# Will this change to a Trainium2 kernel pass its check?

The kernel runs 3 model parts in a row (qformer, siglip, santa) on the 8 cores of one Trainium2 chip. It is written with Tile and Bass and kept as a source tree under src/, which a build step joins into one file. The check builds it, runs it in the instruction-level simulator with the race detector on, and compares the outputs with a reference. The source before the change passes.

## The change

~~~diff
--- a/src/common/carry.py
+++ b/src/common/carry.py
@@ -16,6 +16,8 @@
             base = k.cols(name, at, n)[0:rows, :]
             a = s.dve.did(k.nc.vector.tensor_tensor(self.cols[0:rows, first : first + n], ps[0:rows, first : first + n], base, ALU.add))
         return a
+    def wide(self, n, width):
+        return self.cols[:, 0:n].unsqueeze(2).broadcast_to([128, n, width])
     def col(self, i, lo=0, hi=128):
         return self.cols[lo:hi, i : i + 1]
 
--- a/src/common/ffn.py
+++ b/src/common/ffn.py
@@ -6,10 +6,11 @@
     nc, pe, act = k.nc, s.pe, s.act
     ps = [k.arena.bank(banks[m])[0:n, 0:256] for m, n in enumerate(blocks)]
     marks = []
-    for part, (lo, hi) in enumerate(spans(x.cuts)):
+    for lo, hi in spans(x.cuts):
+        last = hi == x.cuts[-1]
         for m, n in enumerate(blocks):
-            ins = chain(nc, ps[m], [(w[:, j, 128 * m : 128 * m + n], x.block(j)) for j in range(lo, hi)], start=not part, stop=bool(part))
-            if part:
+            ins = chain(nc, ps[m], [(w[:, j, 128 * m : 128 * m + n], x.block(j)) for j in range(lo, hi)], start=lo == 0, stop=last)
+            if last:
                 a = pe.did(ins)
                 act.wait(a)
                 marks.append(act.did(nc.scalar.activation(hid[0:n, m, :], ps[m], ACT.Gelu_apprx_tanh, bias=bias(m))))
--- a/src/common/halves.py
+++ b/src/common/halves.py
@@ -7,7 +7,7 @@
         self.give = give or [put(f"{name}_give{i}", [128, hi - lo, width], BF) for i, (lo, hi) in enumerate(spans(cuts))]
         self.all = [put(f"{name}_all{i}", [128, 8, (hi - lo) * width], BF) for i, (lo, hi) in enumerate(spans(cuts))]
     def names(self):
-        return [f"{self.name}_{i}" for i in range(2)]
+        return [f"{self.name}_{i}" for i in range(len(self.all))]
     def part(self, j):
         return int(j >= self.cuts[1])
     def block(self, j):
--- a/src/common/setup.py
+++ b/src/common/setup.py
@@ -18,6 +18,9 @@
             sem = take()
             act.dma_start(out=view, in_=source).then_inc(sem, 16)
             s.counted(sem, 16, t)
+    k.act_pid = act.partition_id()
+    for t, view, source in qformer_load.value_weights(k, p):
+        k.stream.load(t, (view, source), queue=act)
     with Section(k, "setup") as s:
         k.pid = sp.partition_id()
         for i, (t, view, source) in enumerate(qformer_load.own_weights(k, p)):
@@ -32,9 +35,9 @@
         act.preload_act_table_set("natural_log_exp_and_others")
         c.fill(k, s)
         heads.zeros(k, s, p)
-        s.pool.settle()
-        s.pool.did(nc.gpsimd.memset(k.stack4.raw[:], 0.0))
-    k.act_pid = act.partition_id()
+        for stack in (k.stack3, k.stack4):
+            s.pool.settle()
+            s.pool.did(nc.gpsimd.memset(stack.raw[:], 0.0))
     qformer_load.memory(k, p, k.stream)
     qformer_load.norm_vectors(k, k.stack2)
     more_vectors(k, "vectors2", act, k.stack2)
--- a/src/common/vectors.py
+++ b/src/common/vectors.py
@@ -14,6 +14,11 @@
         assert self.used <= self.rows, name
         out = self.raw[r0 : r0 + step * (rows - 1) + 1 : step, start : start + width]
         self.parts.append((out, src.rearrange("(r w) -> r w", w=width)))
+    def reserve(self, name, n):
+        self.at[name] = (self.used, n)
+        self.used += n
+        assert self.used <= self.rows, name
+        return self.raw[self.used - n : self.used, :]
     def turn(self, k, s, bank):
         ps = k.arena.bank(bank, BF)[:, 0 : self.rows]
         a = s.pe.did(k.nc.tensor.transpose(ps, self.raw[:], k.consts.ident[0 : self.rows, 0 : self.rows]))
--- a/src/main.py
+++ b/src/main.py
@@ -4,7 +4,7 @@
     cols, rows, vec = (None, ALL), (ALL, None), (ALL,)
     spec = {"qformer_w_up": cols, "qformer_b_up": vec, "qformer_w_down": rows}
     pairs = ("core_a", "core_b")
-    spec |= {"qformer_mem": ("hbm", None), "qformer_w_ck": (None, pairs), "qformer_w_cv": (None, pairs), "qformer_b_ck": (pairs,), "qformer_b_cv": (pairs,)}
+    spec |= {"qformer_mem": ("hbm", None), "qformer_w_ck": (None, pairs), "qformer_w_cv": (None, pairs), "qformer_b_ck": (pairs,)}
     for n in ("q", "k", "v"):
         spec |= {"siglip_w_" + n: cols, "siglip_b_" + n: vec}
     past = (ALL, None, None, None)
--- a/src/qformer/layer.py
+++ b/src/qformer/layer.py
@@ -12,18 +12,19 @@
         inputs.turn_x(k, s, p)
     with Section(k, "q_self") as s:
         work = self_attention.project(k, s, p)
-        self_attention.run(k, s, p, work)
+        self_attention.run(k, s, p, work, lambda s: memory.turn(k, s, p, range(0, 1)))
     k.x.scatter("mix0", p.mix_got[0][:], p.mix_give[:])
 def first_out(k, p):
     with Section(k, "q_keys") as s:
-        memory.turn(k, s, p)
+        turned = memory.turn(k, s, p, range(1, 6))
         inputs.turn_own(k, s, p, 3, k.stack2.turn(k, s, 4))
-        memory.keys(k, s, p, 0, 4)
+        memory.keys(k, s, p, 0, 2, turned)
+        s.pe.wait(*turned.values())
     with Section(k, "q_out0") as s:
         ps, a = project(k, s, lambda c: p.w_o[:, c, :], lambda c: p.mix_got[0][:, c, :], 8, 6, 0)
         marks = []
-        fill = [lambda s: memory.keys(k, s, p, 4, 6), lambda s: memory.keys(k, s, p, 6, 8)]
-        fill += [lambda s: marks.append(memory.keys(k, s, p, 8, 11)), lambda s: memory.keys_out(k, s, p, 1, marks[0])]
+        fill = [lambda s: memory.keys(k, s, p, 2, 4), lambda s: memory.keys(k, s, p, 4, 7)]
+        fill += [lambda s: marks.append(memory.keys(k, s, p, 7, 11)), lambda s: memory.keys_out(k, s, p, 1, marks[0])]
         residual.close(k, s, p, ps, (a,), ("q_g_a", "q_b_a", None), fill)
         memory.keys_out(k, s, p, 0, marks[0])
     p.x[0].send(k)
@@ -34,8 +35,7 @@
         for give in p.v_give:
             s.hand(give, (s.act, s.act.n), (s.dve, s.dve.n))
         cross_attention.queries(k, s, p)
-        s.dve.wait(k.stack3.turn(k, s, 1))
-        s.dve.did(k.nc.vector.tensor_tensor(p.xb[:], p.xb[:], k.wide("q_b_co", 32), ALU.add))
+        k.stack3.turn(k, s, 0)
         warm(k, 6)
     k.x.within_pair("v", p.v, p.v_give)
 def cross_half(k, p):
@@ -43,13 +43,16 @@
         s.act.touch(k.attn.pT, k.attn.recip)
         s.dve.touch(k.attn.diag, k.attn.maxes, p.mix_give)
         cross_attention.run(k, s, p)
-        warm(k, 12)
+        warm(k, 7)
     k.x.scatter("mix1", p.mix_got[1][:], p.mix_give[:])
 def second_out(k, p):
     with Section(k, "q_out1") as s:
+        s.dve.wait(p.b_co.make(k, s, lambda c, j: p.w_co[:, c, 128 * j : 128 * j + 128], 8, "q_b_cv", [(0, 6, 128, "q_b_co", 0)], 3))
+        s.dve.did(k.nc.vector.tensor_tensor(p.xb[:], p.xb[:], p.b_co.wide(6, 32), ALU.add))
+        s.dve.settle()
         ps, a = project(k, s, lambda c: p.w_co[:, c, :], lambda c: p.mix_got[1][:, c, :], 8, 6, 0)
         residual.close(k, s, p, ps, (a,), ("q_g_c", "q_b_c", "q_b_down"), [lambda s: warm(k, 2), lambda s: warm(k, 3)])
-        p.b_up.make(k, s, lambda j, m: p.w_up[:, j, 128 * m : 128 * m + 128], 6, "q_b_c", [(0, 3, 128, "q_b_up", 0)], 3)
+        p.b_up.make(k, s, lambda j, m: p.w_up[:, j, 128 * m : 128 * m + 128], 6, "q_b_c", [(0, 3, 128, "q_b_up", 0)], 4)
         warm(k, 18)
         k.nc.scalar.preload_act_table_set("gelu_apprx_tanh_and_others")
     p.x[1].send(k)
--- a/src/qformer/load.py
+++ b/src/qformer/load.py
@@ -22,10 +22,15 @@
     for n in ("b_co", "g_c", "b_c", "b_down", "g_m", "b_m"):
         stack.add("q_" + n, k.ins["qformer_" + n][:], 6)
     stack.add("q_b_up", k.ins["qformer_b_up"][:], 3)
+    rows, src = stack.reserve("q_b_cv", 8), k.ins["qformer_b_cv"].rearrange("(i c) -> i c", c=192)
+    stack.parts += [(rows[0::2, :], src[:, 0:128]), (rows[1::2, 64:128], src[:, 128:192])]
+    return stack.parts
 def own_weights(k, p):
     own = own_columns(k.pid)
-    parts = [(t, t[:], blocks(k, n)[:, :, own]) for n, t in (("w_k", p.w_k), ("w_q", p.w_q), ("w_v", p.w_v))]
-    return [*parts, (p.row_v, p.row_v[:], k.ins["qformer_b_v"][own].unsqueeze(0))]
+    return [(t, t[:], blocks(k, n)[:, :, own]) for n, t in (("w_k", p.w_k), ("w_q", p.w_q))]
+def value_weights(k, p):
+    own = own_columns(k.act_pid)
+    return [(p.w_v, p.w_v[:], blocks(k, "w_v")[:, :, own]), (p.row_v, p.row_v[:], k.ins["qformer_b_v"][own].unsqueeze(0))]
 def memory(k, p, st):
     src = k.ins["qformer_mem"].rearrange("(t p) f -> p t f", p=128)
     for t, cols in zip(p.mem_nat, (slice(0, 768), slice(768, 1408))):
@@ -37,7 +42,6 @@
     out_weights(k, "w_o", p.w_o, st)
 def cross(k, p, st):
     st.load(p.w_cv, (p.w_cv[:], blocks(k, "w_cv")))
-    st.load(p.row_cv, (p.row_cv[:], k.ins["qformer_b_cv"][:].unsqueeze(0)))
     st.load(p.w_cq, (p.w_cq[:], blocks(k, "w_cq")[:, :, own_columns(k.pid)]))
 def out_weights(k, name, t, st):
     src = k.ins["qformer_" + name].rearrange("(j r) c -> r j c", r=192)
--- a/src/qformer/memory.py
+++ b/src/qformer/memory.py
@@ -4,24 +4,26 @@
 from src.qformer.plan import KEYS, TURN, VALUES
 ALU = mybir.AluOpType
 ACT = mybir.ActivationFunctionType
-def turn(k, s, p):
-    freed = []
-    for g, lo in enumerate(range(0, 11, 2)):
-        hi = min(lo + 2, 11)
+def turn(k, s, p, groups):
+    freed = {}
+    for g in groups:
+        lo, hi = 2 * g, min(2 * g + 2, 11)
         nat, first = (p.mem_nat[0], 0) if hi <= 6 else (p.mem_nat[1], 6)
-        if g >= len(TURN):
+        if g - len(TURN) in freed:
             s.pe.wait(freed[g - len(TURN)])
         views = [nat[:, t, 128 * (j - first) : 128 * (j - first) + 128] for j in range(lo, hi) for t in range(4)]
         ps, ins = turn_blocks(k, views, TURN[g % len(TURN)], 128)
         a = s.pe.did(ins)
-        line, copy = (s.dve, k.nc.vector.tensor_copy) if g % 2 else (s.act, k.nc.scalar.copy)
+        line, copy = (s.act, k.nc.scalar.copy) if g in (1, 3) else (s.dve, k.nc.vector.tensor_copy)
         line.wait(a)
-        freed.append(line.did(copy(p.memT[:, lo:hi, :].rearrange("p j (t r) -> p (j t) r", r=128), ps)))
-    s.pe.wait(*freed[-2:])
-    for bank, mark in zip(TURN, [*freed[4:6], *freed[2:4]]):
-        s.hand(bank, mark)
-def keys(k, s, p, lo, hi):
+        freed[g] = line.did(copy(p.memT[:, lo:hi, :].rearrange("p j (t r) -> p (j t) r", r=128), ps))
+        if g + len(TURN) not in groups:
+            s.hand(TURN[g % len(TURN)], freed[g])
+    return freed
+def keys(k, s, p, lo, hi, turned={}):
     for j in range(lo, hi):
+        if j % 2 == 0 and j // 2 in turned:
+            s.pe.wait(turned[j // 2])
         for h in range(2):
             ins = k.nc.tensor.matmul(k.arena.bank(KEYS[h]), lhsT=p.w_ck[:, j, 64 * h : 64 * h + 128], rhs=p.memT[:, j, :], start=j == 0, stop=j == 10)
     return s.pe.did(ins)
@@ -41,8 +43,7 @@
         ps = k.arena.bank(bank)[:, 0:384].rearrange("p (t c) -> p t c", c=192)
         for t in range(2):
             at = 128 * (2 * b + t)
-            chain(nc, ps[:, t, :], [(p.memT[:, j, at : at + 128], p.w_cv[:, j, :]) for j in range(11)], stop=False)
-            ins = nc.tensor.matmul(ps[:, t, :], lhsT=k.consts.ones[0:1, :], rhs=p.row_cv[:], start=False, stop=True)
+            ins = chain(nc, ps[:, t, :], [(p.memT[:, j, at : at + 128], p.w_cv[:, j, :]) for j in range(11)])
         a = s.pe.did(ins)
         line, copy = (s.dve, nc.vector.tensor_copy) if b else (s.act, nc.scalar.copy)
         line.wait(a)
--- a/src/qformer/plan.py
+++ b/src/qformer/plan.py
@@ -5,8 +5,8 @@
 SELF = Rings(rows=(0, 1), shifted=(2, 3), sums=(5,), outputs=(4,))
 CROSS = Rings(rows=(0, 1), shifted=(2, 3), sums=(5,), outputs=(4, 6))
 TURN = (6, 7, 0, 1)
-KEYS, VALUES = (6, 5), (0, 4)
-CUTS = (0, 3, 6)
+KEYS, VALUES = (6, 5), (4, 1)
+CUTS = (0, 6)
 class Plan:
     def __init__(self, m):
         p = m.early.put
@@ -25,9 +25,9 @@
         self.w_up = p("w_up", [128, 6, 384], BF)
         self.w_down = p("w_down", [128, 3, 768], BF)
         self.xT = p("xT", [128, 6, 256], BF)
-        self.row_v, self.row_cv = p("q_row_v", [1, 128], BF), p("q_row_cv", [1, 192], BF)
+        self.row_v = p("q_row_v", [1, 128], BF)
         self.masked_bias = p("masked_bias", [128, 2], F32)
-        self.b_cq, self.b_up = Carried(p, "c_b_cq", 1), Carried(p, "c_b_up", 3)
+        self.b_cq, self.b_up, self.b_co = Carried(p, "c_b_cq", 1), Carried(p, "c_b_up", 3), Carried(p, "c_b_co", 6)
         self.qz = p("qz", [128, 3, 128], BF)
         self.kT = p("kT", [128, 2, 512], BF)
         self.v = p("v", [128, 2, 4 * 128], BF)
--- a/src/qformer/self_attention.py
+++ b/src/qformer/self_attention.py
@@ -29,12 +29,13 @@
             act.wait(m)
             made.append(act.did(nc.scalar.copy(p.v_self[:], vps)))
     return keys, units, values, made
-def run(k, s, p, work):
+def run(k, s, p, work, beside):
     keys, units, values, made = work
     values(0)
     units = [(p.qz[:, u, :], p.kT_self[:], [keys, *units[u]]) for u in range(3)]
     groups = heads.whole(lambda t: p.v_self[:, t, :])
-    fill = [lambda s: None, lambda s: values(1)]
+    nothing = lambda s: None
+    fill = [nothing, lambda s: values(1), nothing, nothing, beside]
     a = attend(k, s, units, 2, (groups, made), SCALE, SELF, k.attn.views(3, 2), heads.finish(k, s, p), fill)
     s.hand(p.mix_give, a)
 
--- a/src/schedule.py
+++ b/src/schedule.py
@@ -38,7 +38,7 @@
         put = m.kept.put
         self.sems = {n: tc.alloc_semaphore("line_" + n) for n in ("pe", "act", "dve", "pool")}
         self.consts, self.norm, self.attn = Consts(self, put), Norm(put), Scratch(put)
-        self.stack, self.stack2, self.stack3, self.stack4 = (Stack(put, f"stack{i}", n) for i, n in enumerate((3, 21, 39, 100)))
+        self.stack, self.stack2, self.stack3, self.stack4 = (Stack(put, f"stack{i}", n) for i, n in enumerate((3, 21, 47, 100)))
         columns = Columns(self.stack, self.stack2, self.stack3, self.stack4)
         self.col, self.wide, self.cols, self.col16 = columns.col, columns.wide, columns.cols, columns.col16
         self.stream, self.warm = Stream(self), Warm(put, BF)
@@ -73,7 +73,7 @@
         more_vectors(k, "vectors3", k.nc.sync, k.stack3)
         qformer.first_out(k, p)
         qformer.cross_queries(k, p)
-        st.after(p.x[0].all[1])
+        st.after(p.x[0].all[-1])
         qformer_load.late(k, p, st)
         qformer_load.ffn_weights(k, p, st)
         qformer.cross_half(k, p)
@@ -82,7 +82,7 @@
         siglip_load.out_rest(k, st)
         santa_load.loads(k, t, st, ("w_k",))
         qformer.second_out(k, p)
-        st.after(p.x[1].all[1])
+        st.after(p.x[1].all[-1])
         siglip_load.loads(k, s, st)
         siglip_load.up_rest(k, s, st)
         qformer.ffn(k, p)
~~~

## Review

The new keys routine waits only on groups found in the dictionary turned, and group 0 is outside range(1, 6), so bank 6 at j 0 is a first suspect. In what order do the sections run?

~~~text
$ cat -n src/schedule.py | sed -n '1,80p'
1	from src.common.arena import BF, Arena
2	from src.common.attend import Scratch
3	from src.common.consts import Consts
4	from src.common.exchange import SP, Exchanges
5	from src.common.lines import Section
6	from src.common.norm import Norm
7	from src.common.rows_out import natural, store
8	from src.common.setup import more_vectors, setup
9	from src.common.stream import Stream
10	from src.common.warm import Warm
11	from src.common.vectors import Columns, Stack
12	from src.qformer import layer as qformer
13	from src.qformer import load as qformer_load
14	from src.qformer.plan import Plan as QformerPlan
15	from src.santa import layer as santa
16	from src.santa import load as santa_load
17	from src.santa import residual as santa_residual
18	from src.santa.plan import Plan as SantaPlan
19	from src.siglip import layer as siglip
20	from src.siglip import load as siglip_load
21	from src.siglip import residual as siglip_residual
22	from src.siglip.pack import pack
23	from src.siglip.plan import Plan as SiglipPlan
24	class Memory:
25	    def __init__(self, a):
26	        self.kept = a.region("kept", 25 * 1024)
27	        self.early = a.region("early", 43520)
28	        self.outs = a.region("outs", 24576)
29	        self.siglip = a.region("siglip", 29120)
30	        self.siglip_out = a.region("siglip_out", 20736)
31	        self.work = a.region("work", 62 * 1024)
32	        self.last = self.work.again(36 * 1024)
33	class State:
34	    def __init__(self, tc, ins, outs):
35	        self.tc, self.nc, self.ins, self.outs = tc, tc.nc, ins, outs
36	        self.arena = Arena(self.nc)
37	        self.memory = m = Memory(self.arena)
38	        put = m.kept.put
39	        self.sems = {n: tc.alloc_semaphore("line_" + n) for n in ("pe", "act", "dve", "pool")}
40	        self.consts, self.norm, self.attn = Consts(self, put), Norm(put), Scratch(put)
41	        self.stack, self.stack2, self.stack3, self.stack4 = (Stack(put, f"stack{i}", n) for i, n in enumerate((3, 21, 39, 100)))
42	        columns = Columns(self.stack, self.stack2, self.stack3, self.stack4)
43	        self.col, self.wide, self.cols, self.col16 = columns.col, columns.wide, columns.cols, columns.col16
44	        self.stream, self.warm = Stream(self), Warm(put, BF)
45	        self.y0_all = self.nc.dram_tensor("y0_all", [8, 32, 768], BF)
46	        self.y1_all = self.nc.dram_tensor("y1_all", [8, 32, 1152], BF)
47	        self.v_rows = self.nc.dram_tensor("v_rows", [12, 128], BF)
48	        self.w_rest = self.nc.dram_tensor("w_rest", [128, 1152], BF)
49	def between(k, p, s):
50	    with Section(k, "q_end") as sec:
51	        a = qformer.close(k, sec, p)
52	        siglip_residual.enter(k, sec, s, p.y0T, a)
53	    s.x[0].send(k)
54	def last(k, s, t):
55	    with Section(k, "s_end") as sec:
56	        santa_residual.enter(k, sec, t, s.y1T, siglip.close(k, sec, s))
57	    t.h.send(k)
58	    k.x.scatter("t_res", t.res_got[:], t.res_give[:].rearrange("p (s f) -> p s f", s=8))
59	def run(tc, ins, outs):
60	    k = State(tc, ins, outs)
61	    m, st = k.memory, k.stream
62	    p, s, t = QformerPlan(m), SiglipPlan(m), SantaPlan(m)
63	    with tc.manual_schedule():
64	        halves = [*p.x, p.y, *s.x, s.y, t.h]
65	        names = ["k", "v", "mix0", "mix1", "y0", "s_mix", "y1", "t_res", "t_q", "t_mix", "t_y", *[n for h in halves for n in h.names()]]
66	        k.x = Exchanges(k, names, [*p.shared(), *s.shared(), *t.shared(), k.y0_all, k.y1_all])
67	        setup(k, p)
68	        qformer_load.first(k, p, st)
69	        qformer.self_half(k, p)
70	        st.after(p.mix_got[0])
71	        qformer_load.cross(k, p, st)
72	        qformer_load.later_vectors(k, k.stack3)
73	        more_vectors(k, "vectors3", k.nc.sync, k.stack3)
74	        qformer.first_out(k, p)
75	        qformer.cross_queries(k, p)
76	        st.after(p.x[0].all[1])
77	        qformer_load.late(k, p, st)
78	        qformer_load.ffn_weights(k, p, st)
79	        qformer.cross_half(k, p)
80	        extra = [*siglip_load.vectors(k, k.stack4), *santa_load.vectors(k, t, k.stack4)]
~~~

Lines 63 to 79 show a manual schedule: setup, self_half, the cross loads, vectors3 at line 73, first_out, cross_queries, cross_half; regions are placed by hand (early 43520 bytes, kept 25 KB). Section, hand, wait, settle and did themselves live in src/common/lines.py. What do wait, did, hand, settle and the end of a Section there order between engines?

~~~text
$ cat -n src/common/lines.py | sed -n '1,80p'
1	import re
2	class Line:
3	    def __init__(self, engine, sem):
4	        self.engine, self.sem, self.n = engine, sem, 0
5	    def did(self, ins):
6	        ins.then_inc(self.sem, 1)
7	        self.n += 1
8	        return self, self.n
9	    def wait(self, *marks):
10	        for line, n in marks:
11	            self.engine.wait_ge(line.sem, n)
12	    def touch(self, *places):
13	        for place in places:
14	            first = [slice(0, 1)] * (len(place.shape) - 1) + [slice(0, 2)]
15	            self.did(self.engine.memzero(place[tuple(first)]))
16	        self.settle()
17	    def settle(self):
18	        if self.n:
19	            self.engine.wait_ge(self.sem, self.n)
20	class Section:
21	    def __init__(self, k, name):
22	        self.k, self.name, self.done, self.handed = k, name, {}, set()
23	        nc = k.nc
24	        engines = {"pe": nc.tensor, "act": nc.scalar, "dve": nc.vector, "pool": nc.gpsimd}
25	        self.pe, self.act, self.dve, self.pool = (Line(e, k.sems[n]) for n, e in engines.items())
26	        self.lines = self.pe, self.act, self.dve, self.pool
27	    def hand(self, tensor, *marks):
28	        tensor = self.k.arena.psum[tensor] if isinstance(tensor, int) else tensor
29	        for line, n in marks:
30	            self.done.setdefault((line.sem, n), []).append(tensor[:])
31	        self.handed.add(tensor.name)
32	    def counted(self, sem, total, *tensors):
33	        self.done[(sem, total)] = [t[:] for t in tensors]
34	        self.handed.update(t.name for t in tensors)
35	    def __enter__(self):
36	        self.guard = self.k.tc.tile_critical(name=self.name, done=self.done)
37	        self.guard.__enter__()
38	        return self
39	    def __exit__(self, kind, value, trace):
40	        if kind is None:
41	            tensors = self.k.arena.tensors
42	            for line in self.lines:
43	                if not line.n:
44	                    continue
45	                body = " ".join(str(i) for i in self.k.nc.cur_bb.bb.instructions if str(i.engine) == str(line.engine.engine))
46	                named = dict.fromkeys(re.findall(r"sym_ap\(([^)]*)\)", body))
47	                rest = [tensors[n][:] for n in named if n in tensors and n not in self.handed]
48	                self.done.setdefault((line.sem, line.n), []).extend(rest)
49	        return self.guard.__exit__(kind, value, trace)
~~~

Lines 5 to 49 answer it: a Section is one tile_critical; the waits given there are those of wait and settle, a handed tensor is listed at the marks given, a counted one at its semaphore's total, any other tensor of the arena at the last count of each line naming it. So the question is whether PE waits in q_keys, before keys at j 0, for the DVE copy of group 4. Does Stack.turn in vectors.py make DVE work, and does it wait on PE?

~~~text
$ cat -n src/common/vectors.py | sed -n '1,75p'
1	from src.common.arena import BF, F32
2	class Stack:
3	    def __init__(self, put, name, rows, dtype=BF):
4	        self.rows, self.used, self.at, self.parts = rows, 0, {}, []
5	        self.raw = put(name + "_raw", [rows, 128], dtype)
6	        self.cols, self.cols16 = put(name + "_cols", [128, rows], F32), put(name + "_cols16", [128, rows], BF)
7	    def add(self, name, src, rows, width=128, start=0, spread=None):
8	        if name not in self.at:
9	            n = 4 if spread else rows
10	            self.at[name] = (self.used, n)
11	            self.used += n
12	        first, step = spread or (0, 1)
13	        r0 = self.at[name][0] + first
14	        assert self.used <= self.rows, name
15	        out = self.raw[r0 : r0 + step * (rows - 1) + 1 : step, start : start + width]
16	        self.parts.append((out, src.rearrange("(r w) -> r w", w=width)))
17	    def turn(self, k, s, bank):
18	        ps = k.arena.bank(bank, BF)[:, 0 : self.rows]
19	        a = s.pe.did(k.nc.tensor.transpose(ps, self.raw[:], k.consts.ident[0 : self.rows, 0 : self.rows]))
20	        s.dve.wait(a)
21	        s.dve.did(k.nc.vector.tensor_copy(self.cols16[:], ps))
22	        return s.dve.did(k.nc.vector.tensor_copy(self.cols[:], ps))
23	class Columns:
24	    def __init__(self, *stacks):
25	        self.stacks = stacks
26	    def find(self, name):
27	        return next((st.cols, *st.at[name]) for st in self.stacks if name in st.at)
28	    def cols(self, name, at, n):
29	        cols, c, _ = self.find(name)
30	        return cols[:, c + at : c + at + n]
31	    def col16(self, name, i):
32	        return next(st.cols16[:, st.at[name][0] + i : st.at[name][0] + i + 1] for st in self.stacks if name in st.at)
33	    def col(self, name, i=0, parts=128, start=0):
34	        cols, c, _ = self.find(name)
35	        return cols[start : start + parts, c + i : c + i + 1]
36	    def wide(self, name, width, lo=0, hi=None):
37	        cols, c, rows = self.find(name)
38	        hi = rows if hi is None else hi
39	        return cols[:, c + lo : c + hi].unsqueeze(2).broadcast_to([128, hi - lo, width])
~~~

Lines 17 to 22 answer it: Stack.turn waits for PE on DVE, then makes two DVE copies and returns the later mark, queued behind the DVE copies of groups 4 and 5. That orders PE only if turn_own makes PE wait on it. Hazards noted: that wait on bank 6, the sizes of the merged bias, users of old part indices, banks 0, 1, 3 and 4. Which waits are there in src/qformer, and where does turn_own start?

~~~text
$ grep -rnE 'def |pe\.wait|dve\.wait\(mark|\[1\]|own\b.*(wait|did)' src/qformer
src/qformer/self_attention.py:9:def project(k, s, p):
src/qformer/self_attention.py:25:    def values(t):
src/qformer/self_attention.py:32:def run(k, s, p, work):
src/qformer/layer.py:9:def self_half(k, p):
src/qformer/layer.py:17:def first_out(k, p):
src/qformer/layer.py:31:def cross_queries(k, p):
src/qformer/layer.py:41:def cross_half(k, p):
src/qformer/layer.py:47:    k.x.scatter("mix1", p.mix_got[1][:], p.mix_give[:])
src/qformer/layer.py:48:def second_out(k, p):
src/qformer/layer.py:50:        ps, a = project(k, s, lambda c: p.w_co[:, c, :], lambda c: p.mix_got[1][:, c, :], 8, 6, 0)
src/qformer/layer.py:55:    p.x[1].send(k)
src/qformer/layer.py:56:def ffn(k, p):
src/qformer/layer.py:58:        marks = up(k, s, p.w_up, p.x[1], FF_BLOCKS, p.b_up.col, p.hid, (0, 1, 2))
src/qformer/layer.py:67:def close(k, s, p):
src/qformer/inputs.py:4:def turn_x(k, s, p):
src/qformer/inputs.py:13:def turn_own(k, s, p, bank, vectors):
src/qformer/plan.py:11:    def __init__(self, m):
src/qformer/plan.py:45:    def shared(self):
src/qformer/plan.py:46:        return [self.kT, self.v, *self.mix_got, *self.x[0].all, *self.x[1].all, *self.y.got]
src/qformer/memory.py:7:def turn(k, s, p):
src/qformer/memory.py:11:        nat, first = (p.mem_nat[0], 0) if hi <= 6 else (p.mem_nat[1], 6)
src/qformer/memory.py:13:            s.pe.wait(freed[g - len(TURN)])
src/qformer/memory.py:20:    s.pe.wait(*freed[-2:])
src/qformer/memory.py:23:def keys(k, s, p, lo, hi):
src/qformer/memory.py:28:def keys_out(k, s, p, h, ready):
src/qformer/memory.py:38:def values(k, s, p):
src/qformer/load.py:2:def own_columns(pid):
src/qformer/load.py:4:def blocks(k, name):
src/qformer/load.py:6:def tokens(k, p):
src/qformer/load.py:8:def own_vectors(k, p, stack, half):
src/qformer/load.py:14:def norm_vectors(k, stack):
src/qformer/load.py:21:def later_vectors(k, stack):
src/qformer/load.py:25:def own_weights(k, p):
src/qformer/load.py:29:def memory(k, p, st):
src/qformer/load.py:33:def first(k, p, st):
src/qformer/load.py:38:def cross(k, p, st):
src/qformer/load.py:42:def out_weights(k, name, t, st):
src/qformer/load.py:45:def late(k, p, st):
src/qformer/load.py:47:def ffn_weights(k, p, st):
src/qformer/heads.py:4:def queries(k, s, p, ps, ready, bias, which):
(49 lines in all)
~~~

Line 20 of memory.py shows the old PE wait on the last two groups, which the change drops; the grep did not show the body of turn_own, which starts at line 13 of inputs.py. Does turn_own make PE or DVE wait on the Stack.turn mark before the first keys matmul writes bank 6, and which banks do turn_x and turn_own use?

~~~text
$ cat -n src/qformer/inputs.py | sed -n '1,30p'
1	from concourse import mybir
2	from src.common.turn import turn_blocks
3	ALU = mybir.AluOpType
4	def turn_x(k, s, p):
5	    nc = k.nc
6	    xT = p.xT[:].rearrange("p j (c i) -> p j c i", i=32)
7	    for g, (rows, tokens, slots) in enumerate(((96, slice(0, 12), slice(0, 8)), (80, slice(12, 32), slice(0, 4)), (80, slice(12, 32), slice(4, 8)))):
8	        ps, ins = turn_blocks(k, [p.x_nat[g][:, 128 * j : 128 * j + 128] for j in range(6)], g, rows)
9	        a = s.pe.did(ins)
10	        s.dve.wait(a)
11	        a = s.dve.did(nc.vector.tensor_copy(xT[:, :, slots, tokens], ps.rearrange("p j (c i) -> p j c i", c=slots.stop - slots.start)))
12	    s.hand(p.xT, a)
13	def turn_own(k, s, p, bank, vectors):
14	    ps, ins = turn_blocks(k, [p.x_own[:, 128 * j : 128 * j + 128] for j in range(6)], bank, 32)
15	    a = s.pe.did(ins)
16	    s.dve.wait(a, vectors)
17	    return s.dve.did(k.nc.vector.tensor_tensor(p.xb[:], ps, k.wide("q_b_o", 32), ALU.add))
~~~

Lines 13 to 17 answer it: in turn_own DVE waits on PE and on the vectors, and PE waits on nothing; first_out gives it bank 3, and turn_x (line 8) uses banks 0 to 2. The group 4 copy from bank 6 thus stays unordered with keys at j 0 unless turn_blocks or the arena adds a wait. Do they, and who still indexes parts or takes a queue?

~~~text
$ grep -rnE '(turn|arena|stream)\.py.*|def turn_blocks|def bank|psum|wait_ge|pe\.wait|\.part\(|(all|give|got)\[|queue|def load' src/common
src/common/turn.py:2:def turn_blocks(k, views, bank, rows):
src/common/norm.py:33:    pe.wait(*ready)
src/common/norm.py:46:    pe.wait(a)
src/common/halves.py:14:        i = self.part(j)
src/common/halves.py:15:        return self.all[i][:].rearrange("p c (j t) -> p c j t", t=self.width)[:, :, j - self.cuts[i], :]
src/common/halves.py:17:        i = self.part(j)
src/common/halves.py:18:        return self.give[i][:, j - self.cuts[i], :]
src/common/halves.py:21:            k.x.gather(n, got[:], given[:].rearrange("p j t -> p (j t)"))
src/common/halves.py:29:        k.x.scatter(self.names()[i], self.got[i][:], self.give[i][:])
src/common/halves.py:34:                ins = k.nc.tensor.matmul(ps[:, 32 * lo : 32 * hi], lhsT=k.consts.ident[:], rhs=got[:, c, :], start=c == 0, stop=c == 7)
src/common/arena.py:12:        self.psum = [nc.alloc_psum_tensor(f"bank{i}", [128, 512], F32) for i in range(8)]
src/common/arena.py:13:        self.tensors = {t.name: t for t in self.psum}
src/common/arena.py:28:    def bank(self, i, dtype=F32):
src/common/arena.py:29:        ap = self.psum[i][:]
src/common/lines.py:11:            self.engine.wait_ge(line.sem, n)
src/common/lines.py:19:            self.engine.wait_ge(self.sem, self.n)
src/common/lines.py:28:        tensor = self.k.arena.psum[tensor] if isinstance(tensor, int) else tensor
src/common/stream.py:14:    def load(self, tensor, *parts, reads=(), run=RUN, queue=None):
src/common/stream.py:15:        sem, queue = self.take(), queue or self.k.nc.sync
src/common/stream.py:21:                queue.keepalive_nop([queue.lower_ap(gate[:])])
src/common/stream.py:23:                queue.dma_start(out=view, in_=source).then_inc(sem, 16)
src/common/setup.py:15:        nc.vector.wait_ge(sem, 16)
src/common/setup.py:41:def more_vectors(k, name, queue, stack, extra=()):
src/common/setup.py:45:            queue.dma_start(out=view, in_=source).then_inc(sem, 16)
src/common/ffn.py:22:    out = y.give[i][:].rearrange("p s (j t) -> p j s t", t=32)
src/common/ffn.py:30:                    pe.wait(ready[m])
src/common/ffn.py:38:    s.hand(y.give[i], *marks)
src/common/exchange.py:15:        inc = self.c.remote_dma_broadcast_einops(got[:, 0:8, :], given[:], remote_sem=self.sem[name], rearrange="R p S f -> S p R f")
src/common/exchange.py:17:            out, src = got[64 * h : 64 * h + 64, 8, :], rest[32 * h : 32 * h + 8, :, :]
src/common/exchange.py:19:        self.c.wait_inc(self.sem[name], inc, acquire=[got[:]])
src/common/exchange.py:39:                self.c.remote_dma(got[:, e, :], given[h][:], remote_sem=self.sem[name], **self._to(arm, rank - e + h))
src/common/exchange.py:40:        self.c.wait_inc(self.sem[name], 2 * 16, acquire=[got[:]])
src/common/attend.py:10:    def banks(self):
src/common/attend.py:22:        pe.wait(*ready)
src/common/attend.py:26:                pe.wait(read[i - len(rings.rows)])
src/common/attend.py:39:        pe.wait(turned[u])
src/common/attend.py:43:                pe.wait(exped[i - len(rings.shifted)])
src/common/attend.py:55:            pe.wait(summed[u - len(rings.sums)])
src/common/attend.py:57:            pe.wait(freed[u - len(rings.outputs)])
src/common/attend.py:60:            pe.wait(exped[u * pieces + c])
(41 lines in all)
~~~

The grep answers it: no wait is printed for turn.py, line 2 or otherwise, nor for arena.py; stream.py line 14 already takes a queue; in halves.py lines 15 and 18 take their index from part(j), while line 29 uses an i whose source is not printed. Bank 6 therefore keeps no PE wait on the group 4 copy before keys at j 0. Do the docs say by what rule the detector decides a race in PSUM?

~~~text
$ grep -rnE '[Rr]ace' docs
(library or docs, not printed)
~~~

The hits were mostly the word trace; no printed line gave the detector's rule, so that stays open. Open hazards: bank 6, the merged bias and its zero rows, the value banks 4 and 1, part indices of the output halves. Which banks, marks and readers does memory.py hold around the changed functions, and does keys_out or values wait on anything that orders bank 6?

~~~text
$ cat -n src/qformer/memory.py | sed -n '1,60p'
1	from concourse import mybir
2	from src.common.matmul import chain
3	from src.common.turn import turn_blocks
4	from src.qformer.plan import KEYS, TURN, VALUES
5	ALU = mybir.AluOpType
6	ACT = mybir.ActivationFunctionType
7	def turn(k, s, p):
8	    freed = []
9	    for g, lo in enumerate(range(0, 11, 2)):
10	        hi = min(lo + 2, 11)
11	        nat, first = (p.mem_nat[0], 0) if hi <= 6 else (p.mem_nat[1], 6)
12	        if g >= len(TURN):
13	            s.pe.wait(freed[g - len(TURN)])
14	        views = [nat[:, t, 128 * (j - first) : 128 * (j - first) + 128] for j in range(lo, hi) for t in range(4)]
15	        ps, ins = turn_blocks(k, views, TURN[g % len(TURN)], 128)
16	        a = s.pe.did(ins)
17	        line, copy = (s.dve, k.nc.vector.tensor_copy) if g % 2 else (s.act, k.nc.scalar.copy)
18	        line.wait(a)
19	        freed.append(line.did(copy(p.memT[:, lo:hi, :].rearrange("p j (t r) -> p (j t) r", r=128), ps)))
20	    s.pe.wait(*freed[-2:])
21	    for bank, mark in zip(TURN, [*freed[4:6], *freed[2:4]]):
22	        s.hand(bank, mark)
23	def keys(k, s, p, lo, hi):
24	    for j in range(lo, hi):
25	        for h in range(2):
26	            ins = k.nc.tensor.matmul(k.arena.bank(KEYS[h]), lhsT=p.w_ck[:, j, 64 * h : 64 * h + 128], rhs=p.memT[:, j, :], start=j == 0, stop=j == 10)
27	    return s.pe.did(ins)
28	def keys_out(k, s, p, h, ready):
29	    ps, bias, give = k.arena.bank(KEYS[h]), k.col(f"q_b_ck{h}"), p.k_give[h]
30	    line = (s.act, s.dve)[h]
31	    line.wait(ready)
32	    if h:
33	        a = line.did(k.nc.vector.tensor_scalar(give[:], ps, bias, None, ALU.add))
34	    else:
35	        a = line.did(k.nc.scalar.activation(give[:], ps, ACT.Identity, bias=bias))
36	    s.hand(KEYS[h], a)
37	    s.hand(give, a)
38	def values(k, s, p):
39	    nc = k.nc
40	    for b, bank in enumerate(VALUES):
41	        ps = k.arena.bank(bank)[:, 0:384].rearrange("p (t c) -> p t c", c=192)
42	        for t in range(2):
43	            at = 128 * (2 * b + t)
44	            chain(nc, ps[:, t, :], [(p.memT[:, j, at : at + 128], p.w_cv[:, j, :]) for j in range(11)], stop=False)
45	            ins = nc.tensor.matmul(ps[:, t, :], lhsT=k.consts.ones[0:1, :], rhs=p.row_cv[:], start=False, stop=True)
46	        a = s.pe.did(ins)
47	        line, copy = (s.dve, nc.vector.tensor_copy) if b else (s.act, nc.scalar.copy)
48	        line.wait(a)
49	        for h in range(2):
50	            out = p.v_give[h][:, 256 * b : 256 * b + 256].rearrange("p (t c) -> p t c", c=128)
51	            a = line.did(copy(out, ps[:, :, 64 * h : 64 * h + 128]))
52	        s.hand(bank, a)
~~~

Lines 28 to 52 answer it: keys_out and values wait on PE from ACT or DVE and give PE no wait; in plan.py bank 6 is both TURN[0], used by group 4, and KEYS[0]. Whether the detector judges that pair by semaphore order is still open after the docs grep. What do the libraries say of race detection?

~~~text
$ grep -rnE 'race_detect|RaceDetect|race detector|data race|[Hh]appens.before|vector clock' lib/concourse
(library or docs, not printed)
~~~

The grep points to race_detector.pyi, whose lines 75, 112 and 186 show a detector that keeps clocks of senders, likely judging by order; its PSUM rule was not shown. Do the w_co loads in src/qformer/load.py leave the row halves that the merged value bias multiplies?

~~~text
$ cat -n src/qformer/load.py | sed -n '1,56p'
1	from concourse import bass
2	def own_columns(pid):
3	    return bass.ds(pid // 2 * 192 + pid % 2 * 64, 128)
4	def blocks(k, name):
5	    return k.ins["qformer_" + name].rearrange("(j p) c -> p j c", p=128)
6	def tokens(k, p):
7	    return [(t[:], k.ins["qformer_x"][lo:hi, :]) for t, (lo, hi) in zip(p.x_nat, ((0, 96), (96, 176), (176, 256)))]
8	def own_vectors(k, p, stack, half):
9	    own = own_columns(k.pid)
10	    for name in ("b_k", "b_q"):
11	        stack.add("q_" + name, k.ins["qformer_" + name][own], 1)
12	    stack.add("mask", half[k.pid, :], 1)
13	    return stack.parts
14	def norm_vectors(k, stack):
15	    for n in ("b_o", "g_a", "b_a"):
16	        stack.add("q_" + n, k.ins["qformer_" + n][:], 6)
17	    for h in range(2):
18	        stack.add(f"q_b_ck{h}", k.ins["qformer_b_ck"][64 * h : 64 * h + 128], 1)
19	    stack.add("q_b_cq", k.ins["qformer_b_cq"][own_columns(k.act_pid)], 1)
20	    return stack.parts
21	def later_vectors(k, stack):
22	    for n in ("b_co", "g_c", "b_c", "b_down", "g_m", "b_m"):
23	        stack.add("q_" + n, k.ins["qformer_" + n][:], 6)
24	    stack.add("q_b_up", k.ins["qformer_b_up"][:], 3)
25	def own_weights(k, p):
26	    own = own_columns(k.pid)
27	    parts = [(t, t[:], blocks(k, n)[:, :, own]) for n, t in (("w_k", p.w_k), ("w_q", p.w_q), ("w_v", p.w_v))]
28	    return [*parts, (p.row_v, p.row_v[:], k.ins["qformer_b_v"][own].unsqueeze(0))]
29	def memory(k, p, st):
30	    src = k.ins["qformer_mem"].rearrange("(t p) f -> p t f", p=128)
31	    for t, cols in zip(p.mem_nat, (slice(0, 768), slice(768, 1408))):
32	        st.load(t, (t[:], src[:, :, cols]), queue=k.nc.scalar)
33	def first(k, p, st):
34	    x = k.ins["qformer_x"]
35	    st.load(p.w_ck, (p.w_ck[:], blocks(k, "w_ck")))
36	    st.load(p.x_own, (p.x_own[0:12, :], x[bass.ds(k.pid * 12, 12), :]), (p.x_own[12:32, :], x[bass.ds(k.pid * 20 + 96, 20), :]))
37	    out_weights(k, "w_o", p.w_o, st)
38	def cross(k, p, st):
39	    st.load(p.w_cv, (p.w_cv[:], blocks(k, "w_cv")))
40	    st.load(p.row_cv, (p.row_cv[:], k.ins["qformer_b_cv"][:].unsqueeze(0)))
41	    st.load(p.w_cq, (p.w_cq[:], blocks(k, "w_cq")[:, :, own_columns(k.pid)]))
42	def out_weights(k, name, t, st):
43	    src = k.ins["qformer_" + name].rearrange("(j r) c -> r j c", r=192)
44	    st.load(t, *[(t[:, e::2, :], src[64 * e : 64 * e + 128, :, :]) for e in range(2)])
45	def late(k, p, st):
46	    out_weights(k, "w_co", p.w_co, st)
47	def ffn_weights(k, p, st):
48	    st.load(p.w_up, (p.w_up[:], blocks(k, "w_up")))
49	    st.load(p.w_down, (p.w_down[:], blocks(k, "w_down")))
~~~

Halves and plan matter for the single cut. Does the class in src/common/halves.py that carries the summed outputs own a list named all, and does any place there still assume two parts?

~~~text
$ cat -n src/common/halves.py | sed -n '1,45p'
1	from src.common.arena import BF
2	def spans(cuts):
3	    return list(zip(cuts, cuts[1:]))
4	class Gathered:
5	    def __init__(self, put, name, cuts, width, give=None):
6	        self.name, self.cuts, self.width = name, cuts, width
7	        self.give = give or [put(f"{name}_give{i}", [128, hi - lo, width], BF) for i, (lo, hi) in enumerate(spans(cuts))]
8	        self.all = [put(f"{name}_all{i}", [128, 8, (hi - lo) * width], BF) for i, (lo, hi) in enumerate(spans(cuts))]
9	    def names(self):
10	        return [f"{self.name}_{i}" for i in range(2)]
11	    def part(self, j):
12	        return int(j >= self.cuts[1])
13	    def block(self, j):
14	        i = self.part(j)
15	        return self.all[i][:].rearrange("p c (j t) -> p c j t", t=self.width)[:, :, j - self.cuts[i], :]
16	    def own(self, j):
17	        i = self.part(j)
18	        return self.give[i][:, j - self.cuts[i], :]
19	    def send(self, k):
20	        for n, got, given in zip(self.names(), self.all, self.give):
21	            k.x.gather(n, got[:], given[:].rearrange("p j t -> p (j t)"))
22	class Scattered:
23	    def __init__(self, put, name, cuts):
24	        self.name, self.cuts = name, cuts
25	        self.give, self.got = ([put(f"{name}_{n}{i}", [128, 8, 32 * (hi - lo)], BF) for i, (lo, hi) in enumerate(spans(cuts))] for n in ("give", "got"))
26	    def names(self):
27	        return [f"{self.name}_{i}" for i in range(2)]
28	    def send(self, k, i):
29	        k.x.scatter(self.names()[i], self.got[i][:], self.give[i][:])
30	    def fold(self, k, s, bank):
31	        ps = k.arena.bank(bank)[:, 0 : 32 * self.cuts[-1]]
32	        for (lo, hi), got in zip(spans(self.cuts), self.got):
33	            for c in range(8):
34	                ins = k.nc.tensor.matmul(ps[:, 32 * lo : 32 * hi], lhsT=k.consts.ident[:], rhs=got[:, c, :], start=c == 0, stop=c == 7)
35	        return ps.rearrange("p (j t) -> p j t", t=32), s.pe.did(ins)
~~~

Load lines 42 to 44 give odd w_co chunks rows 64 to 191, so half zero bias rows fit; halves.py lines 22 to 29 show Scattered with no all list and names fixed at two, untouched by the change. Which classes take CUTS, which sends use an index, and which lines name a bank in self attention?

~~~text
$ grep -rnE 'CUTS|Scattered\(|Gathered\(|\.send\(k, |down\(k|qformer/self_attention.*bank|x\[[01]\]\.(all|give|names)|vps|(self_attention|project).*ps =|y\.send' src
src/schedule.py:76:        st.after(p.x[0].all[1])
src/schedule.py:85:        st.after(p.x[1].all[1])
src/schedule.py:94:        st.after(s.x[0].all[1])
src/schedule.py:103:        st.after(s.x[1].all[1])
src/schedule.py:107:        k.x.to_first("y0", k.y0_all[:, :, :], lambda r: k.y0_all[r], p.y0[:], behind=s.x[1].all[1])
src/common/ffn.py:19:def down(k, s, w, hid, ready, y, i, blocks, banks):
src/qformer/self_attention.py:12:    vps = a.bank(5)[:, 0:256].rearrange("p (t c) -> p t c", c=128)
src/qformer/self_attention.py:26:        chain(nc, vps[:, t, :], [(p.xT[:, j, 128 * t : 128 * t + 128], p.w_v[:, j, :]) for j in range(6)], stop=False)
src/qformer/self_attention.py:27:        m = pe.did(nc.tensor.matmul(vps[:, t, :], lhsT=ones[0:1, :], rhs=p.row_v[:], start=False, stop=True))
src/qformer/self_attention.py:30:            made.append(act.did(nc.scalar.copy(p.v_self[:], vps)))
src/qformer/layer.py:60:        down(k, s, p.w_down, p.hid, marks, p.y, 0, FF_BLOCKS, (3, 4))
src/qformer/layer.py:61:    p.y.send(k, 0)
src/qformer/layer.py:63:        down(k, s, p.w_down, p.hid, [], p.y, 1, FF_BLOCKS, (6,))
src/qformer/layer.py:66:    p.y.send(k, 1)
src/qformer/plan.py:9:CUTS = (0, 3, 6)
src/qformer/plan.py:41:        x0 = Gathered(p, "x0", CUTS, 32)
src/qformer/plan.py:42:        self.x = [x0, Gathered(p, "x1", CUTS, 32, x0.give)]
src/qformer/plan.py:44:        self.y = Scattered(p, "y", (0, 4, 6))
src/qformer/plan.py:46:        return [self.kT, self.v, *self.mix_got, *self.x[0].all, *self.x[1].all, *self.y.got]
src/qformer/residual.py:4:from src.qformer.plan import CUTS
src/qformer/residual.py:18:    cuts = (0, 6) if end else CUTS
src/santa/plan.py:4:CUTS = (0, 8, 16)
src/santa/plan.py:17:        self.h = Gathered(p, "t_h", CUTS, 12)
src/santa/residual.py:4:from src.santa.plan import CUTS
src/santa/residual.py:13:    layer_norm(k, s, y1T[:, :, 0:12], [first], 9, 7, 12, EPS, lambda lo, hi: wide("t_g_a", 12, lo, hi), 1, CUTS, emit, fill)
src/siglip/layer.py:27:        down(k, s, p.w_down, p.hid, marks, p.y, 0, FF_BLOCKS, (4, 5, 6))
src/siglip/layer.py:28:    p.y.send(k, 0)
src/siglip/layer.py:30:        down(k, s, p.w_down, p.hid, [], p.y, 1, FF_BLOCKS, (1, 2))
src/siglip/layer.py:33:    p.y.send(k, 1)
src/siglip/plan.py:5:CUTS = (0, 5, 9)
src/siglip/plan.py:22:        x0 = Gathered(p, "s_x0", CUTS, 32)
src/siglip/plan.py:23:        self.x = [x0, Gathered(p, "s_x1", CUTS, 32, x0.give)]
src/siglip/plan.py:32:        self.y = Scattered(p, "s_y", (0, 6, 9))
src/siglip/plan.py:34:        return [*self.x[0].all, *self.x[1].all, self.mix_got, *self.y.got]
src/siglip/residual.py:5:from src.siglip.plan import CUTS
src/siglip/residual.py:9:        give = p.x[0].give[p.x[0].part(lo)]
src/siglip/residual.py:15:    layer_norm(k, s, y0T[:], [ready], 6, 3, 32, EPS, lambda lo, hi: wide("s_g_a", 32, lo, hi), 3, CUTS, emit(k, s, p), fill)
src/siglip/residual.py:23:    layer_norm(k, s, total(k, ps, p.xb, p.r), [ready], 9, 0, 32, EPS, lambda lo, hi: wide("s_g_m", 32, lo, hi), 1, CUTS, emit(k, s, p), fill)
~~~

The last grep shows that Gathered takes CUTS for x0 and x1 and that y keeps (0, 4, 6), so both indexed sends stay valid; for self attention it shows bank 5 at line 12. Still open: the arena fit, stack3 zeroing order, the norm fill slots, and the detector's PSUM rule. Does the run report the bank 6 overlap between the group 4 copy and the keys?

## Verdict

1. The change splits memory.turn: group 0 runs in q_self, groups 1 to 5 in q_keys. keys now waits per group through turned. It also uses a single cut, moves the value bias into b_co and changes banks.
2. Bank 6 is TURN[0] and KEYS[0]. In q_keys group 4 (4 % 4 = 0) is transposed into bank 6 and copied out by DVE. The first keys matmul, j 0, h 0, start true, overwrites bank 6.
3. Before, memory.py line 20 made PE wait on groups 4 and 5 before keys.
4. Now j 0 looks up group 0, absent from range(1, 6), and j 1 looks up nothing, so keys(0, 2) gives no wait of its own. The wait on all turned values comes after keys(0, 2). Group 5 waits on group 1, which ACT copies. Stack.turn and turn_own (inputs.py 13 to 17) make DVE wait on PE, with no PE wait on DVE. Inside a Section the printed lines give explicit waits alone, and hand acts on later sections. Nothing orders the DVE read before the PE write: this should fire.
5. Single cut: y keeps (0, 4, 6), part(j) gives 0 for j below 6, and the changed lines use all[-1]; closed for those lines. Merged bias: load.py 42 to 44 fit the half rows; the order of the stack3 zeroing is open.
6. Open and weighed lower: arena fit, norm fill slots, banks 4 and 1 for values. The detector's PSUM rule was not read; a clock-based report is likely.

Forecast: data race.

## The check

~~~text
tile_stack_qformer_siglip_santa.py: 45 modules, 1580 lines
E   concourse.bass_interp.WorkerRaceCondition: Worker process crashed during simulation: 1 (exit code 1), 2 (exit code 1), 3 (exit code 1), 4 (exit code 1), 5 (exit code 1), 6 (exit code 1), 7 (exit code 1), 8 (exit code 1)
E   Worker 1 raised bass_rust.PsumBankConflict: PSUM bank conflict (core 0): PE WRITE(bank6) and the earlier DVE READ(bank6) both use PSUM bank 6, partitions 0-31, and nothing orders them: the earlier instruction is DVE instruction #23 and engine PE is only synchronized with DVE instructions through #21. Two engines may not access one 2048-byte PSUM bank within the same 32-partition quadrant at the same time, reads included and whether or not their bytes overlap (here partitions 0-127 on DVE and 0-127 on PE): the bank is one single-ported RAM per partition and the hardware does not arbitrate. On trn2 the NEFF runs to completion and NRT reports TRAINIUM_NC_ERROR_TYPE_PSUM_COLLISION (NRT_EXEC_COMPLETED_WITH_ERR, code 1004), a colliding read can return corrupted data and a colliding Activation or DVE write is mostly dropped; measured for every pairing of a PE write, an Activation read or write and a DVE read or write in one block, clean across quadrants and across banks. Order the two with a semaphore wait, or put them on different banks. (neuron-cc's scheduler fences such pairs, in a p
E   Prior Instruction I-565 : DVE TensorCopy wait:S[line_pe]>=25 out=[dt.bfloat16@timed_kernel/memT_132_set+4096:[[5632, 128], [1, 1024]]] in=[dt.bfloat16@bank6_set:[[1024, 128], [1, 1024]]]  update:S[line_dve]++1 layer=timed_kernel
E   Current Instruction I-586 :  PE Matmult wait:S[ring4]>=32 out=[dt.float32@bank6_set:[[512, 128], [1, 512]]] in=[dt.bfloat16@timed_kernel/memT_132_set:[[5632, 128], [1, 512]], dt.bfloat16@timed_kernel/w_ck_130_set:[[2112, 128], [1, 128]]] start_tensor_calc=True stop_tensor_calc=False tile_size=(128, 128) tile_position=(0, 0)  layer=timed_kernel
E   Prior READ AP: PhysicalAccessPattern(ap=[[1024, 128], [1, 1024]], offset=0, dtype=dt.bfloat16, dynamic_ap_info=None, memref='bank6', memsetref='bank6_set', shape_register=None, bass_ap=None)
E   Current WRITE AP: PhysicalAccessPattern(ap=[[512, 128], [1, 512]], offset=0, dtype=dt.float32, dynamic_ap_info=None, memref='bank6', memsetref='bank6_set', shape_register=None, bass_ap=None)
E   Prior Instruction Traceback:
E     File "test_sim_stack_qformer_siglip_santa.py", line 1161, in test_tile_stack_qformer_siglip_santa
E       _rtest()
E     File "test_sim_stack_qformer_siglip_santa.py", line 867, in test_tile_stack_qformer_siglip_santa
E       _ret = tile_stack_qformer_siglip_santa_kernel(tc, ins, outs)
E     File "src/main.py:14, in tile_stack_qformer_siglip_santa_kernel
E       schedule__run(tc, ins, outs)
E     File "src/schedule.py:74, in schedule__run
E       qformer_layer__first_out(k, p)
E     File "src/qformer/layer.py:19, in qformer_layer__first_out
E       turned = qformer_memory__turn(k, s, p, range(1, 6))
E     File "src/qformer/memory.py:19, in qformer_memory__turn
E       freed[g] = line.did(copy(p.memT[:, lo:hi, :].rearrange("p j (t r) -> p (j t) r", r=128), ps))
E   Current Instruction Traceback:
E     File "test_sim_stack_qformer_siglip_santa.py", line 1161, in test_tile_stack_qformer_siglip_santa
E       _rtest()
E     File "test_sim_stack_qformer_siglip_santa.py", line 867, in test_tile_stack_qformer_siglip_santa
E       _ret = tile_stack_qformer_siglip_santa_kernel(tc, ins, outs)
E     File "src/main.py:14, in tile_stack_qformer_siglip_santa_kernel
E       schedule__run(tc, ins, outs)
E     File "src/schedule.py:74, in schedule__run
E       qformer_layer__first_out(k, p)
E     File "src/qformer/layer.py:21, in qformer_layer__first_out
E       qformer_memory__keys(k, s, p, 0, 2, turned)
E     File "src/qformer/memory.py:28, in qformer_memory__keys
E       ins = k.nc.tensor.matmul(k.arena.bank(qformer_plan__KEYS[h]), lhsT=p.w_ck[:, j, 64 * h : 64 * h + 128], rhs=p.memT[:, j, :], start=j == 0, stop=j == 10)
E   (The other workers' errors are in this exception's `raised`, and on stderr.)
1 failed
~~~

## Finding the cause

The run answers it: the detector reports PE WRITE of bank 6 against the earlier DVE READ, with PE synchronized with DVE only through instruction 21 while the reader is 23. The fix is likely a wait before the first keys call. How does the changed src/qformer/layer.py order the turns, the first keys matmuls and the remaining keys?

~~~text
$ cat -n src/qformer/layer.py | sed -n '8,40p'
8	ALU = mybir.AluOpType
9	def self_half(k, p):
10	    with Section(k, "q_in") as s:
11	        warm(k, 5)
12	        inputs.turn_x(k, s, p)
13	    with Section(k, "q_self") as s:
14	        work = self_attention.project(k, s, p)
15	        self_attention.run(k, s, p, work, lambda s: memory.turn(k, s, p, range(0, 1)))
16	    k.x.scatter("mix0", p.mix_got[0][:], p.mix_give[:])
17	def first_out(k, p):
18	    with Section(k, "q_keys") as s:
19	        turned = memory.turn(k, s, p, range(1, 6))
20	        inputs.turn_own(k, s, p, 3, k.stack2.turn(k, s, 4))
21	        memory.keys(k, s, p, 0, 2, turned)
22	        s.pe.wait(*turned.values())
23	    with Section(k, "q_out0") as s:
24	        ps, a = project(k, s, lambda c: p.w_o[:, c, :], lambda c: p.mix_got[0][:, c, :], 8, 6, 0)
25	        marks = []
26	        fill = [lambda s: memory.keys(k, s, p, 2, 4), lambda s: memory.keys(k, s, p, 4, 7)]
27	        fill += [lambda s: marks.append(memory.keys(k, s, p, 7, 11)), lambda s: memory.keys_out(k, s, p, 1, marks[0])]
28	        residual.close(k, s, p, ps, (a,), ("q_g_a", "q_b_a", None), fill)
29	        memory.keys_out(k, s, p, 0, marks[0])
30	    p.x[0].send(k)
31	    k.x.within_pair("k", p.kT, p.k_give)
32	def cross_queries(k, p):
33	    with Section(k, "q_cross_q") as s:
34	        memory.values(k, s, p)
35	        for give in p.v_give:
36	            s.hand(give, (s.act, s.act.n), (s.dve, s.dve.n))
37	        cross_attention.queries(k, s, p)
38	        k.stack3.turn(k, s, 0)
39	        warm(k, 6)
40	    k.x.within_pair("v", p.v, p.v_give)
~~~

Lines 19 to 22 of layer.py answer it: the turns, then turn_own, then keys(0, 2, turned), and the wait on all turned values after those keys. The order wanted is the group 4 copy before the first keys matmul. Does a PE wait on turned[4] ahead of line 21 remove the conflict on bank 6 and let the check pass?

The message names PE WRITE of bank 6, a matmul from keys called at layer.py line 21, against the earlier DVE READ, the copy of turn into memT at element offset 4096; PE is synchronized with DVE only through 21, the reader is 23. Offset 4096 is 8 blocks of 512, so j 8 and 9: group 4, in TURN[0], bank 6, which is also KEYS[0]. The change replaced the PE wait on the last two groups by a lookup in turned per pair of blocks. For j 0 that looks up group 0, which is absent from range(1, 6), and the wait in line 22 stands after keys(0, 2). That guards memT but not the bank that the first matmul overwrites.

~~~diff
--- a/src/qformer/layer.py
+++ b/src/qformer/layer.py
@@ -18,6 +18,7 @@
     with Section(k, "q_keys") as s:
         turned = memory.turn(k, s, p, range(1, 6))
         inputs.turn_own(k, s, p, 3, k.stack2.turn(k, s, 4))
+        s.pe.wait(turned[4])
         memory.keys(k, s, p, 0, 2, turned)
         s.pe.wait(*turned.values())
     with Section(k, "q_out0") as s:
~~~

PE will wait for the DVE copy of group 4 before it overwrites bank 6, so this conflict should go. The wait cannot block, since that copy needs only transposes already ahead on PE. The check likely passes; a later fault, hidden so far by this stop, remains possible.

~~~text
tile_stack_qformer_siglip_santa.py: 45 modules, 1581 lines
Relative error of output 0 in the simulator: 3.471e-03
Relative error of output 1 in the simulator: 4.517e-03
Relative error of output 2 in the simulator: 5.254e-03
1 passed
~~~

## Why

In src/qformer/plan.py bank 6 is both TURN[0] and KEYS[0]. In the q_keys section, turn transposes group 4 into bank 6 and DVE copies it to memT; the first matmul of keys then writes bank 6 on PE. The change dropped the PE wait on the last two groups at the end of turn. Its lookup for j 0 asks for group 0, absent from range(1, 6), and the wait on all turned values came after keys(0, 2). The first run raised WorkerRaceCondition, with a PsumBankConflict between that PE write and the DVE read. Adding s.pe.wait(turned[4]) before keys(0, 2), the sole edit, made the check pass. In these runs, the first keys matmul into bank 6 held with a PE wait on the group 4 copy ahead of it, and failed with that wait behind it.

Read before the verdict: src/schedule.py:1-80, src/common/lines.py:1-80, src/common/vectors.py:1-75, src/qformer/inputs.py:1-30, src/qformer/memory.py:1-60, src/qformer/load.py:1-56, src/common/halves.py:1-45.
